# Will this change to a Trainium2 kernel pass its check?

The kernel runs 3 model parts in a row (gpt2xl, stablelm, starcoder3) on the 8 cores of one Trainium2 chip. It is written with Tile and Bass and kept as a source tree under src/, which a build step joins into one file. The check builds it, runs it in the instruction-level simulator with the race detector on, and compares the outputs with a reference. The source before the change passes.

## The change

~~~diff
--- a/src/common/down.py
+++ b/src/common/down.py
@@ -4,14 +4,15 @@
 def new_part(cx, width):
     cx.parts += 1
     return cx.arena.tile("part", [128, width], BF16, cx.parts % 2)
-def partial_rows(cx, part, hid, columns, kt, weights, width, cut, at_once=1):
-    def group(lo):
+def partial_rows(cx, parts, kt, weights, width, cut):
+    def group(part, hid, columns, lo):
         engine = cx.pipeline.engine()
         copy = lambda acc: cx.nc.scalar.copy(part[:, lo : lo + cut], acc) if engine == "scalar" else cx.nc.vector.tensor_copy(part[:, lo : lo + cut], acc)
         return Group([128, cut], [(whole, [(hid[:r, k, columns], weights[k][:r, lo : lo + cut]) for k, _, r in kt])], [(engine, copy)])
-    for lo in range(0, width, cut * at_once):
-        cx.pipeline.section([group(at) for at in range(lo, min(width, lo + cut * at_once), cut)], [hid, *weights.tiles], [part])
-        yield
+    cuts = range(0, width, cut)
+    groups = [group(*p, lo) for p in parts for lo in cuts]
+    writes = [(part, len(cuts) * (i + 1)) for i, (part, _, _) in enumerate(parts)]
+    cx.pipeline.section(groups, [*{id(hid): hid for _, hid, _ in parts}.values(), *weights.tiles], writes)
 def sum_in_columns(cx, out, first, boxes, stacks, columns):
     nc = cx.nc
     for m, col, n in columns:
--- a/src/common/pipeline.py
+++ b/src/common/pipeline.py
@@ -18,7 +18,7 @@
         banks = [cx.arena.bank(self.ring, g.shape, F32) for g in groups[:depth]]
         done = {}
         with cx.tc.tile_critical(name="pipeline", done=done):
-            count, last = dict.fromkeys(self.emptied, 0), []
+            count, last, counts = dict.fromkeys(self.emptied, 0), [], []
             for i, g in enumerate(groups):
                 bank = banks[i % depth]
                 if i >= depth:
@@ -36,10 +36,14 @@
                     count[engine] += 1
                     before, value = self.emptied[engine], count[engine]
                 last.append((engine, value))
+                counts.append(dict(count))
             done[(self.filled, len(groups))] = [*reads, *banks]
             for engine, n in count.items():
                 if n:
-                    done[(self.emptied[engine], n)] = [*reads, *writes, *banks]
+                    done.setdefault((self.emptied[engine], n), []).extend([*reads, *banks])
+                    for tile, groups_of_it in writes:
+                        if counts[groups_of_it - 1][engine]:
+                            done.setdefault((self.emptied[engine], counts[groups_of_it - 1][engine]), []).append(tile)
     def engine(self):
         self.turn += 1
         return ("scalar", "vector")[self.turn % 2]
--- a/src/gpt2xl/mlp_down.py
+++ b/src/gpt2xl/mlp_down.py
@@ -3,11 +3,15 @@
 from src.gpt2xl.config import CHUNKS, D, DOWN_CUT, FF_OWN, KT, OWN, own_span
 from src.gpt2xl.oproj import split_rows
 from src.stablelm import config as stablelm
-def tile(cx, st, name, j, at_once=4):
-    at = 128 * (j - CHUNKS[name][0])
-    part = down.new_part(cx, D)
-    yield from down.partial_rows(cx, part, st.hid[name], slice(at, at + 128), ktiles(FF_OWN), st.wdn, D, DOWN_CUT, at_once)
-    cx.ex.scatter_rows(cx.ex.boxes[f"part{j}"], part)
+def tiles(cx, st, name, js):
+    hid, parts = st.hid[name], []
+    for j in js:
+        at = 128 * (j - CHUNKS[name][0])
+        parts.append((down.new_part(cx, D), hid, slice(at, at + 128)))
+    down.partial_rows(cx, parts, ktiles(FF_OWN), st.wdn, D, DOWN_CUT)
+    for j, (part, _, _) in zip(js, parts):
+        cx.ex.scatter_rows(cx.ex.boxes[f"part{j}"], part)
+    yield
 def finish(cx, st, name, js):
     nc, o, n = cx.nc, OWN * js[0], OWN * len(js)
     own = slice(o, o + n)
--- a/src/gpt2xl/mlp_up.py
+++ b/src/gpt2xl/mlp_up.py
@@ -15,7 +15,7 @@
         return Group([128, 8, n], [(whole, [(st.wup[k][:, 128 * m : 128 * m + 128], box[:, :, k, :]) for k, _ in KP])], [("scalar", gelu)])
     groups = [group(m) for m in range(6)]
     for n_groups in sections:
-        cx.pipeline.section(groups[:n_groups], [*st.wup.tiles, box, cx.vec.table("b_up")], [hid])
+        cx.pipeline.section(groups[:n_groups], [*st.wup.tiles, box, cx.vec.table("b_up")], [(hid, n_groups)])
         del groups[:n_groups]
         yield
 def local(cx, st, name):
--- a/src/schedule.py
+++ b/src/schedule.py
@@ -67,7 +67,7 @@
         plan3.key_loads(cx, st3)
         cache.start(cx, st3)
         keys = cache.run(cx, st3)
-        run_stages(mlp_down.tile(cx, st, "A", 0), mlp_down.tile(cx, st, "A", 1), mlp_up.local(cx, st, "B"))
+        run_stages(mlp_down.tiles(cx, st, "A", (0, 1)), mlp_up.local(cx, st, "B"))
         steps(keys, 3)
         up, finish = mlp_up.chunk(cx, st, "B", (2, 1, 3)), mlp_down.finish(cx, st, "A", (0, 1))
         weave(up, finish)
@@ -111,16 +111,17 @@
     run_stages(norm, project, mlp_up.local(cx, st, "A"))
     plan2.gate_up_loads(cx, st2, (3,), after=gate(cx))
 def third_layer(cx, st, st2, st3):
+    tile = lambda j: mlp_down.tiles(cx, st, "B", (j,))
+    run_stages(tile(2))
     norm = norm3.run(cx, st3, st.y0[0])
     steps(norm, 1)
     plan3.value_loads(cx, st3, after=gate(cx))
     plan3.o_loads(cx, st3)
     output = output2.run(cx, st2, st.rows["A"])
     weave((norm, 3), part(output, 2))
-    run_stages(norm3.residual(cx, st3), qkv3.run(cx, st3), output, mlp_down.tile(cx, st, "B", 2))
-    run_stages(mlp_down.tile(cx, st, "B", 3))
-    weave((chain(scores.queries(cx, st3), scores.new_keys(cx, st3), scores.run(cx, st3)), 3), mlp_down.tile(cx, st, "B", 4, 2))
-    run_stages(mlp_down.tile(cx, st, "B", 5), mlp_down.finish(cx, st, "B", (2, 3)))
+    run_stages(norm3.residual(cx, st3), qkv3.run(cx, st3), output, tile(3))
+    weave((chain(scores.queries(cx, st3), scores.new_keys(cx, st3), scores.run(cx, st3)), 3), tile(4))
+    run_stages(tile(5), mlp_down.finish(cx, st, "B", (2, 3)))
     run_stages(mix.run(cx, st3), mlp_down.finish(cx, st, "B", (4, 5)))
     run_stages(mix.columns(cx, st3), oproj3.run(cx, st3))
 def tiles(cx, boxes):
--- a/src/stablelm/down.py
+++ b/src/stablelm/down.py
@@ -3,11 +3,11 @@
 from src.stablelm.config import D, DOWN_CUT, KT_HID
 def run(cx, st, boxes):
     st.part = [down.new_part(cx, D), down.new_part(cx, D)]
-    for j, part in enumerate(st.part):
-        yield from down.partial_rows(cx, part, st.hid, slice(128 * j, 128 * j + 128), KT_HID, st.wdn, D, DOWN_CUT, 4)
-        if j == 0:
-            for name, rows in zip(boxes, (slice(1, 33, 2), slice(33, 49, 2))):
-                cx.ex.gather_rows(cx.ex.boxes[name], part[rows, :])
+    parts = [(part, st.hid, slice(128 * j, 128 * j + 128)) for j, part in enumerate(st.part)]
+    down.partial_rows(cx, parts, KT_HID, st.wdn, D, DOWN_CUT)
+    for name, rows in zip(boxes, (slice(1, 33, 2), slice(33, 49, 2))):
+        cx.ex.gather_rows(cx.ex.boxes[name], st.part[0][rows, :])
+    yield
 def scatter(cx, st):
     for j, part in enumerate(st.part):
         cx.ex.scatter_rows(cx.ex.boxes[f"d2_{j}"], part)
--- a/src/stablelm/gate_up.py
+++ b/src/stablelm/gate_up.py
@@ -19,6 +19,6 @@
         silu = lambda acc: nc.scalar.activation(act[rows], acc[rows, 0], ACT.Silu)
         times = lambda acc: nc.vector.tensor_tensor(st.hid[rows, m, :TOKENS], act[rows], up(acc), ALU.mult)
         return Group([128, 2, TOKENS], fill, [("scalar", silu), ("vector", times)])
-    cx.pipeline.section([group(m) for m in range(6)], [*st.parts, st.hT], [st.hid, *acts])
+    cx.pipeline.section([group(m) for m in range(6)], [*st.parts, st.hT], [(t, 6) for t in (st.hid, *acts)])
     yield
 
~~~

## Review

How does a section of src/common/pipeline.py wait on banks, how are emptied and filled counts set, and which tiles does done list?

~~~text
$ cat -n src/common/pipeline.py | sed -n '1,60p'
1	from dataclasses import dataclass, field
2	from src.common.context import F32
3	@dataclass
4	class Group:
5	    shape: list
6	    fill: list
7	    stages: list = field(default_factory=list)
8	class Pipeline:
9	    def __init__(self, cx, ring="acc"):
10	        self.cx, self.ring = cx, ring
11	        self.filled = cx.tc.alloc_semaphore("filled")
12	        self.emptied = {e: cx.tc.alloc_semaphore("emptied_" + e) for e in ("scalar", "vector")}
13	        self.turn = 0
14	    def section(self, groups, reads, writes):
15	        cx, nc = self.cx, self.cx.nc
16	        depth = len(cx.arena.rings[self.ring])
17	        assert all(g.shape == groups[0].shape for g in groups)
18	        banks = [cx.arena.bank(self.ring, g.shape, F32) for g in groups[:depth]]
19	        done = {}
20	        with cx.tc.tile_critical(name="pipeline", done=done):
21	            count, last = dict.fromkeys(self.emptied, 0), []
22	            for i, g in enumerate(groups):
23	                bank = banks[i % depth]
24	                if i >= depth:
25	                    engine, value = last[i - depth]
26	                    nc.tensor.wait_ge(self.emptied[engine], value)
27	                for part, pairs in g.fill:
28	                    pairs = list(pairs)
29	                    for k, (lhsT, rhs) in enumerate(pairs):
30	                        mm = nc.tensor.matmul(part(bank), lhsT, rhs, start=k == 0, stop=k == len(pairs) - 1)
31	                mm.then_inc(self.filled, 1)
32	                before, value = self.filled, i + 1
33	                for engine, issue in g.stages:
34	                    getattr(nc, engine).wait_ge(before, value)
35	                    issue(bank).then_inc(self.emptied[engine], 1)
36	                    count[engine] += 1
37	                    before, value = self.emptied[engine], count[engine]
38	                last.append((engine, value))
39	            done[(self.filled, len(groups))] = [*reads, *banks]
40	            for engine, n in count.items():
41	                if n:
42	                    done[(self.emptied[engine], n)] = [*reads, *writes, *banks]
43	    def engine(self):
44	        self.turn += 1
45	        return ("scalar", "vector")[self.turn % 2]
46	def whole(bank):
47	    return bank
~~~

The change moves tile 2 of chunk B ahead of norm3 in third_layer. What do lines 76 to 150 of src/schedule.py show of the layers and their order?

~~~text
$ cat -n src/schedule.py | sed -n '76,150p'
76	        norm = norm2.run(cx, st2, st.y0)
77	        steps(norm, 1)
78	        plan2.down_loads(cx, st2, after=gate(cx))
79	        plan3.query_loads(cx, st3)
80	        plan3.key_value_loads(cx, st3)
81	        run_stages(norm, gate_up.run(cx, st2))
82	        qkv3.rotation(cx, st3)
83	        run_stages(down2.run(cx, st2, ("spec16", "spec8")))
84	        down2.scatter(cx, st2)
85	        cx.ex.open(tiles(cx, BOXES3) | {"y0_rest": gathered[:], "y1_gathered": gathered1[:]}, plan.LATE_PUSHES + plan2.LATE_PUSHES + plan3.PUSHES)
86	        third_layer(cx, st, st2, st3)
87	    cx.ex.close()
88	def first_half(cx, st, st2, st3, vectors):
89	    a, b, c = STEPS
90	    statistics = ln1.statistics(cx, st)
91	    steps(statistics, 1)
92	    cx.vec.turn(cx, vectors[0])
93	    run_stages(ln1.normalize(cx, st, a), ln1.columns(cx, st, a, "quad"))
94	    qkv.third_head(cx, st)
95	    run_stages(statistics)
96	    vectors += [cx.vec.load(cx, f"vec{i + 1}", v(cx)) for i, v in enumerate((plan.late_vectors, plan2.vectors, plan3.vectors))]
97	    weave(qkv.chunk(cx, st, a), (chain(ln1.normalize(cx, st, ("own", *b)), ln1.columns(cx, st, "own", "odd"), ln1.columns(cx, st, b, "odd")), 2))
98	    second = chain(head24.project(cx, st), ln1.normalize(cx, st, c), ln1.columns(cx, st, c, "odd"), ln1.residual(cx, st))
99	    weave(qkv.chunk(cx, st, b), (attention.tiles(cx, st, a), 2), (second, 2))
100	    weave(qkv.chunk(cx, st, c), (attention.tiles(cx, st, b), 2))
101	    plan.down_loads(cx, st)
102	    plan2.gate_up_loads(cx, st2, (0, 1, 2))
103	    for v in vectors[1:]:
104	        cx.vec.turn(cx, v)
105	    ln2.start(cx, st)
106	    mlp_up.start(cx, st)
107	    weave(attention.tiles(cx, st, c, "turns"), chain(head24.attend(cx, st), oproj.chunk(cx, st, "A")))
108	    norm, project = ln2.chunk(cx, st, "A"), oproj.chunk(cx, st, "B")
109	    steps(norm, 4)
110	    steps(project, 1)
111	    run_stages(norm, project, mlp_up.local(cx, st, "A"))
112	    plan2.gate_up_loads(cx, st2, (3,), after=gate(cx))
113	def third_layer(cx, st, st2, st3):
114	    norm = norm3.run(cx, st3, st.y0[0])
115	    steps(norm, 1)
116	    plan3.value_loads(cx, st3, after=gate(cx))
117	    plan3.o_loads(cx, st3)
118	    output = output2.run(cx, st2, st.rows["A"])
119	    weave((norm, 3), part(output, 2))
120	    run_stages(norm3.residual(cx, st3), qkv3.run(cx, st3), output, mlp_down.tile(cx, st, "B", 2))
121	    run_stages(mlp_down.tile(cx, st, "B", 3))
122	    weave((chain(scores.queries(cx, st3), scores.new_keys(cx, st3), scores.run(cx, st3)), 3), mlp_down.tile(cx, st, "B", 4, 2))
123	    run_stages(mlp_down.tile(cx, st, "B", 5), mlp_down.finish(cx, st, "B", (2, 3)))
124	    run_stages(mix.run(cx, st3), mlp_down.finish(cx, st, "B", (4, 5)))
125	    run_stages(mix.columns(cx, st3), oproj3.run(cx, st3))
126	def tiles(cx, boxes):
127	    return {n: cx.arena.tile("box_" + n, s, *(t or [BF16])) for n, (s, _, _, *t) in boxes.items()}
128	def shape_bytes(shape, dtype=BF16):
129	    size = dtype_bytes(dtype)
130	    for n in shape[1:]:
131	        size *= n
132	    return size
~~~

The part tiles leave through scatter_rows and gather_rows of cx.ex. What do lines 1 to 80 of src/common/exchange.py show of who reads the part and in which order pushes go?

~~~text
$ cat -n src/common/exchange.py | sed -n '1,80p'
1	from src.common.context import CORES
2	class Exchange:
3	    def __init__(self, cx):
4	        self.cx, self.boxes, self.opened, self.used = cx, {}, None, 0
5	    def open(self, boxes, pushes):
6	        self.close()
7	        self.boxes.update(boxes)
8	        self.opened = self.cx.tc.collective(replica_groups=[list(range(CORES))], shared_outs=list(boxes.values()), sems=pushes)
9	        self.cc, self.used = self.opened.__enter__(), 0
10	    def close(self):
11	        if self.opened:
12	            self.opened.__exit__(None, None, None)
13	    def push(self, dst, src, pattern, mode, **sizes):
14	        sem = self.cc.sems[self.used]
15	        self.used += 1
16	        inc = self.cc.remote_dma_broadcast_einops(dst, src, remote_sem=sem, sizes=sizes or None, **{mode: pattern})
17	        self.cc.wait_inc(sem, inc, acquire=[dst])
18	    def scatter_rows(self, dst, src):
19	        self.push(dst, src, "R (S a) c -> S (R a) c", "rearrange", S=CORES, a=src.shape[0] // CORES)
20	    def scatter_side(self, dst, src):
21	        self.push(dst, src, "R (S a) c -> S a R c", "rearrange", S=CORES, a=src.shape[0] // CORES)
22	    def gather_rows(self, dst, src):
23	        self.push(dst, src, "R a c -> S (R a) c", "repeat")
24	    def gather_side(self, dst, src):
25	        self.push(dst, src, "R a c -> S a R c", "repeat")
~~~

The section of pipeline.py gives banks, reads and writes to tile_critical through done. Hazards to settle: the early count of part 0, part slot 1 reuse, banks, and the moved tile 2. Which pages of docs describe done?

~~~text
$ grep -rnE 'done=|tile_critical|critical' docs
(library or docs, not printed)
~~~

Which lines give the part, hid and box regions of gpt2xl?

~~~text
$ grep -rnE '"part|"hidB|part\{|BOXES|PUSHES|d2_' src
src/starcoder3/plan.py:20:EARLY_BOXES = {"spec16": ([128, Y1], "l2n", "l3a"), "spec8": ([64, Y1], "l2n", "l3a")}
src/starcoder3/plan.py:21:BOXES = {"q3": ([24, OWN_COLS], "l3a", "l3b"), "kv3": ([1, 3, 2, 8, 32], "l3a", "l3c"), "m3": ([24, 8, OWN_COLS], "l3a", "l3c"),
src/starcoder3/plan.py:23:EARLY_PUSHES, PUSHES = 2, 2 + 1 + 1
src/schedule.py:18:BOXES2 = plan2.BOXES | plan3.EARLY_BOXES
src/schedule.py:19:BOXES3 = plan.LATE_BOXES | plan3.BOXES
src/schedule.py:20:ALL_BOXES = plan.BOXES | plan.MIDDLE_BOXES | BOXES2 | BOXES3
src/schedule.py:30:        boxes = [Region("box_" + n, shape_bytes(s, *t), a, b) for n, (s, a, b, *t) in ALL_BOXES.items()]
src/schedule.py:53:    cx.ex.open(tiles(cx, plan.BOXES), plan.PUSHES)
src/schedule.py:61:        cx.ex.open(tiles(cx, plan.MIDDLE_BOXES), plan.MIDDLE_PUSHES)
src/schedule.py:75:        cx.ex.open(tiles(cx, BOXES2), plan2.PUSHES + plan3.EARLY_PUSHES)
src/schedule.py:85:        cx.ex.open(tiles(cx, BOXES3) | {"y0_rest": gathered[:], "y1_gathered": gathered1[:]}, plan.LATE_PUSHES + plan2.LATE_PUSHES + plan3.PUSHES)
src/common/down.py:6:    return cx.arena.tile("part", [128, width], BF16, cx.parts % 2)
src/gpt2xl/plan.py:20:    Region("hidA", 3072, "ob", "dn"), Region("hidB", 6144, "mlpB", "l3c"), Region("hidL", 384, "attn", "l3c"),
src/gpt2xl/plan.py:21:    Region("part", 4096, "dn", "l3c", 2), Region("xd", 4992, "attn", "l3c"),
src/gpt2xl/plan.py:28:BOXES = {"stats1": ([128, 6, 2], "ln1", "qkv", F32), "kv24": ([96, 8, 128], "ln1", "attn"), "mix": ([128, 8, QKV], "ln1", "attn"), "h2A": ([128, 8, 13, 32], "ln1", "ob")}
src/gpt2xl/plan.py:29:MIDDLE_BOXES = {"stats2": ([128, 2, 2], "ob", "l2n", F32), "h2B": ([128, 8, 13, 64], "ob", "mlpB"), **{f"part{j}": ([128, D], "ob", "dn") for j in (0, 1)},
src/gpt2xl/plan.py:31:LATE_BOXES = {f"part{j}": ([128, D], "l3a", "l3c") for j in range(2, 6)}
src/gpt2xl/plan.py:32:PUSHES, MIDDLE_PUSHES, LATE_PUSHES = 1 + 1 + 6 + 1, 1 + 2 + 2 + 1, 8
src/gpt2xl/mlp_down.py:10:    cx.ex.scatter_rows(cx.ex.boxes[f"part{j}"], part)
src/gpt2xl/mlp_down.py:16:    boxes = [(cx.ex.boxes[f"part{j}"], OWN * i) for i, j in enumerate(js)]
src/stablelm/down.py:13:        cx.ex.scatter_rows(cx.ex.boxes[f"d2_{j}"], part)
src/stablelm/output.py:8:    boxes = [(cx.ex.boxes[f"d2_{j}"], 16 * j) for j in (0, 1)]
src/stablelm/plan.py:13:BOXES = {"d2_0": ([128, D], "l2n", "l3c"), "d2_1": ([128, D], "l2n", "l3c")}
src/stablelm/plan.py:14:PUSHES, LATE_PUSHES = 2, 2
~~~

The docs grep pointed to programming-models/02-tile.md lines 118 to 160 for done. What rules hold for two counts of one semaphore, for tiles under several keys and for the waits of increments?

~~~text
$ cat -n docs/trainium-docs/programming-models/02-tile.md | sed -n '116,172p'
(library or docs, not printed)
~~~

Tile 2 now stands ahead of norm3.run. Which rings, boxes and tiles does src/starcoder3/norm.py use?

~~~text
$ cat -n src/starcoder3/norm.py | sed -n '1,60p'
1	from src.common import down, evac, mm, norms
2	from src.common.context import ALU, BF16, F32
3	from src.stablelm.config import COLUMNS, y0_columns
4	from src.starcoder3.config import D, EPS, KT, OWN_COLS, TOKENS, Y1
5	def run(cx, st, y0):
6	    nc, c = cx.nc, cx.consts
7	    x = cx.arena.bank("acc", [128, 16, TOKENS], F32)
8	    residual = lambda m: [(y0[0:48, col : col + n], c.ident[0:48, 1:48:2], slice(base, base + n)) for col, n, base in y0_columns(m)]
9	    boxes = [(cx.ex.boxes["spec16"], 0), (cx.ex.boxes["spec8"], 16)]
10	    down.sum_in_columns(cx, x, residual, boxes, [c.stack16, c.stack8], COLUMNS)
11	    st.x = cx.arena.tile("x3T", [128, 16, TOKENS], BF16)
12	    evac.copy(cx, st.x, x, act=False)
13	    yield
14	    st.h = cx.arena.tile("h3T", [128, 24, TOKENS], BF16)
15	    work = cx.arena.tile("ln3_c", [128, 16, TOKENS], F32)
16	    yield from norms.columns(cx, st.h, st.x, work, KT, D, EPS, cx.vec("g3", 0, 24), cx.vec("b3", 0, 24), "ln3")
17	def residual(cx, st):
18	    nc = cx.nc
19	    turned = cx.arena.bank("wide", [TOKENS, Y1], BF16)
20	    for m, col, n in COLUMNS:
21	        mm.transpose(cx, turned[:, col : col + n], st.x[:, m, :])
22	    rows = cx.arena.tile("x3r", [TOKENS, D], BF16)
23	    evac.copy(cx, rows[:, :Y1], turned)
24	    evac.copy(cx, rows[:, Y1:], turned[:, : D - Y1])
25	    st.xo = cx.arena.tile("x3o", [TOKENS, OWN_COLS], F32)
26	    nc.vector.tensor_tensor(st.xo, rows[:, cx.own(0, OWN_COLS, OWN_COLS)], st.bo, ALU.add)
27	    yield
~~~

A section takes its banks from ring acc, and so does norm. Which lines take a bank from which ring?

~~~text
$ grep -rnE '\.bank\(|"acc"|"pair"|"turns"|ring' src
src/starcoder3/mix.py:5:    mix = cx.arena.bank("mix", [128, PAIRS, GROUP], F32)
src/starcoder3/mix.py:8:        turned = cx.arena.bank("wide", [128, BLOCKS, rows], BF16)
src/starcoder3/mix.py:13:        last = cx.arena.bank("tr", [1, rows], BF16)
src/starcoder3/mix.py:25:    turned = cx.arena.bank("tr", [24, 3, HEAD], BF16)
src/starcoder3/mix.py:34:    turned = cx.arena.bank("tr", [128, 3, 8, 24], BF16)
src/starcoder3/norm.py:7:    x = cx.arena.bank("acc", [128, 16, TOKENS], F32)
src/starcoder3/norm.py:19:    turned = cx.arena.bank("wide", [TOKENS, Y1], BF16)
src/starcoder3/cache.py:9:        turned = cx.arena.bank("wide", [128, BLOCKS, 128], BF16)
src/starcoder3/scores.py:5:    turned = cx.arena.bank("tr", [128, 3, 24], BF16)
src/starcoder3/scores.py:16:    acc = cx.arena.bank("tr", [128, PAIRS], F32)
src/starcoder3/scores.py:22:    acc = cx.arena.bank("tr", [128, PAIRS], F32)
src/starcoder3/scores.py:30:        s = cx.arena.bank("triple", [128, KEYS], F32)
src/starcoder3/qkv.py:14:    acc = cx.arena.bank("mix", [128, 4, TOKENS], F32)
src/starcoder3/qkv.py:24:    turned = cx.arena.bank("acc", [TOKENS, 448], F32)
src/starcoder3/oproj.py:6:    acc = cx.arena.bank("mix", [128, 3, TOKENS], F32)
src/starcoder3/oproj.py:14:    turned = cx.arena.bank("acc", [TOKENS, 3, HEAD], F32)
src/schedule.py:16:RINGS = {"acc": [(0, 1), (1, 1)], "tr": [(2, 1)], "turns": [(2, 1), (1, 1)], "mix": [(3, 1)], "wide": [(4, 2), (6, 2)], "half": [(4, 1), (6, 1)],
src/schedule.py:17:         "quad": [(4, 1), (5, 1), (6, 1), (7, 1)], "odd": [(5, 1), (7, 1)], "triple": [(4, 3)], "pair": [(0, 2)]}
src/schedule.py:107:    weave(attention.tiles(cx, st, c, "turns"), chain(head24.attend(cx, st), oproj.chunk(cx, st, "A")))
src/common/down.py:25:    turned = cx.arena.bank("wide", [n, out.shape[1]], BF16)
src/common/arena.py:41:    def __init__(self, tc, stack, regions, phases, rings):
src/common/arena.py:46:        self.rings, self.turn, self.made = rings, dict.fromkeys(rings, 0), 0
src/common/arena.py:56:    def bank(self, ring, shape, dtype):
src/common/arena.py:57:        runs = self.rings[ring]
src/common/arena.py:58:        first, count = runs[self.turn[ring] % len(runs)]
src/common/arena.py:59:        self.turn[ring] += 1
src/common/arena.py:63:        assert size <= count * BANK_BYTES, (ring, shape)
src/common/arena.py:65:        return self.psum.tile(list(shape), dtype, offset=first * BANK_BYTES, name=f"{ring}_{self.made}", tag=f"{ring}_{self.made}")
src/common/stream.py:7:        self.ring = [cx.tc.alloc_semaphore(f"stream{i}") for i in range(RING)]
src/common/stream.py:9:        sem = self.ring[self.loads % RING]
src/common/consts.py:47:        turned = cx.arena.bank("tr", [128, n // 2], F32)
src/common/pipeline.py:9:    def __init__(self, cx, ring="acc"):
src/common/pipeline.py:10:        self.cx, self.ring = cx, ring
src/common/pipeline.py:16:        depth = len(cx.arena.rings[self.ring])
src/common/pipeline.py:18:        banks = [cx.arena.bank(self.ring, g.shape, F32) for g in groups[:depth]]
src/common/norms.py:32:def rows_to_columns(cx, out, tiles, pieces, gain, bias, ring, reuse=()):
src/common/norms.py:39:        turned = cx.arena.bank(ring, [128, len(ks), tokens], BF16)
src/common/norms.py:61:    total = arena.bank("odd", [128, n], F32)
src/common/norms.py:70:    var = arena.bank("odd", [128, n], F32)
src/build.py:6:module's names by string (globals(), getattr on a module), assignments to another module's names.
(64 lines in all)
~~~

Values of done count from the section entry, and tiles under several keys need all of them; an increment waits for the previous section's full count. The kernel side of done requires true values. The groups per part depend on the width and cut. What are D, DOWN_CUT and KT_HID of stablelm and gpt2xl, and how is ktiles built?

~~~text
$ grep -rnE '^D\b|^D,|DOWN_CUT|KT_HID|def ktiles|CHUNKS|return \[\(k|TOKENS =|TOKENS,|, D =|Y1' src
src/starcoder3/norm.py:4:from src.starcoder3.config import D, EPS, KT, OWN_COLS, TOKENS, Y1
src/starcoder3/norm.py:19:    turned = cx.arena.bank("wide", [TOKENS, Y1], BF16)
src/starcoder3/norm.py:22:    rows = cx.arena.tile("x3r", [TOKENS, D], BF16)
src/starcoder3/norm.py:23:    evac.copy(cx, rows[:, :Y1], turned)
src/starcoder3/norm.py:24:    evac.copy(cx, rows[:, Y1:], turned[:, : D - Y1])
src/starcoder3/norm.py:25:    st.xo = cx.arena.tile("x3o", [TOKENS, OWN_COLS], F32)
src/starcoder3/config.py:1:TOKENS, D, OWN_COLS, Y1 = 24, 3072, 384, 2048
src/starcoder3/plan.py:4:from src.starcoder3.config import BLOCKS, D, HEAD, KEYS, OWN_COLS, PAIRS, TOKENS, Y1
src/starcoder3/plan.py:20:EARLY_BOXES = {"spec16": ([128, Y1], "l2n", "l3a"), "spec8": ([64, Y1], "l2n", "l3a")}
src/starcoder3/plan.py:44:    st.bo = cx.arena.tile("bo3", [TOKENS, OWN_COLS], BF16)
src/starcoder3/qkv.py:24:    turned = cx.arena.bank("acc", [TOKENS, 448], F32)
src/starcoder3/qkv.py:28:    rows = cx.arena.tile("q3r", [TOKENS, 448], BF16)
src/starcoder3/oproj.py:14:    turned = cx.arena.bank("acc", [TOKENS, 3, HEAD], F32)
src/starcoder3/oproj.py:17:    y = cx.arena.tile("y2o", [TOKENS, OWN_COLS], BF16)
src/common/context.py:12:def ktiles(n):
src/common/context.py:13:    return [(k, 128 * k, min(128, n - 128 * k)) for k in range(-(-n // 128))]
src/gpt2xl/config.py:2:TOKENS, D, HEAD, FF = 768, 1600, 64, 6400
src/gpt2xl/config.py:9:CHUNKS = {"A": (0, 1), "B": (2, 3, 4, 5)}
src/gpt2xl/config.py:13:ROW_CHUNKS = [(400 * i, 400 * i + 400) for i in range(4)]
src/gpt2xl/config.py:15:DOWN_CUT = 400
src/gpt2xl/config.py:17:    js = CHUNKS[chunk]
src/gpt2xl/config.py:20:    js = CHUNKS[chunk]
src/gpt2xl/plan.py:5:from src.gpt2xl.config import CHUNKS, D, FF_LOCAL, FF_OWN, LAST_HEAD, QKV, own_span, span
src/gpt2xl/plan.py:25:    *(Region("ln2" + c + s, n * own_span(c)[1] * 13, *LN2_PHASES[c]) for c in CHUNKS for s, n in (("_t", 4), ("_sq", 2))),
src/gpt2xl/plan.py:26:    *(Region("ln2" + c + s, 4 * own_span(c)[1], *LN2_PHASES[c]) for c in CHUNKS for s in ("_mean", "_rstd", "_bits")),
src/gpt2xl/mlp_down.py:3:from src.gpt2xl.config import CHUNKS, D, DOWN_CUT, FF_OWN, KT, OWN, own_span
src/gpt2xl/mlp_down.py:7:    at = 128 * (j - CHUNKS[name][0])
src/gpt2xl/mlp_down.py:9:    yield from down.partial_rows(cx, part, st.hid[name], slice(at, at + 128), ktiles(FF_OWN), st.wdn, D, DOWN_CUT, at_once)
src/gpt2xl/mlp_down.py:27:        norms.share_row_stats(cx, rows, stablelm.ROW_CHUNKS, stablelm.EPS, cx.ex.boxes["stats2"], 1)
src/gpt2xl/ln1.py:3:from src.gpt2xl.config import D, EPS, KT, OWN, PIECES, ROW_CHUNKS, STEPS, TILES
src/gpt2xl/ln1.py:21:    st.stats |= zip(first, norms.row_stats(cx, [st.x[j] for j in first], ROW_CHUNKS, EPS, 0)[1])
src/gpt2xl/ln1.py:25:    st.stats["own"] = norms.share_row_stats(cx, st.x["own"], ROW_CHUNKS, EPS, box, 2)
src/stablelm/down.py:3:from src.stablelm.config import D, DOWN_CUT, KT_HID
src/stablelm/down.py:7:        yield from down.partial_rows(cx, part, st.hid, slice(128 * j, 128 * j + 128), KT_HID, st.wdn, D, DOWN_CUT, 4)
src/stablelm/norm.py:3:from src.stablelm.config import PIECES, REPEATS, TOKENS, Y0
src/stablelm/config.py:2:TOKENS, D, FF_OWN, EPS = 192, 2048, 704, 1e-6
src/stablelm/config.py:4:ROW_CHUNKS = [(400 * i, 400 * i + 400) for i in range(4)] + [(0, D - Y0)]
src/stablelm/config.py:7:KT_HID = ktiles(FF_OWN)
src/stablelm/config.py:9:DOWN_CUT = 512
src/stablelm/output.py:3:from src.stablelm.config import COLUMNS, D, TOKENS, y0_columns
(41 lines in all)
~~~

Both widths give four groups: 1600 by 400 and 2048 by 512. The push of part2 is now the first push after the late collective is opened. Which lines of lib/concourse/tile.py order a send after the readiness of its boxes and define wait_inc?

~~~text
$ grep -rnE 'def (wait_inc|remote_dma_broadcast|collective|__enter__|_ready|_signal)|acquire|in the order|same order|shared_outs' lib/concourse/tile.py
(library or docs, not printed)
~~~

The listing pointed to lib/concourse/tile.py 727 to 810. What does wait_inc demand of the order of sends and acquired boxes?

~~~text
$ cat -n lib/concourse/tile.py | sed -n '727,800p'
(library or docs, not printed)
~~~

The first late pushes before the change came from the norm to qkv path. What pushes does src/starcoder3/qkv.py make, and are its banks closed before it yields?

~~~text
$ cat -n src/starcoder3/qkv.py | sed -n '1,50p'
1	from src.common import evac, mm
2	from src.common.context import ALU, BF16, F32
3	from src.starcoder3.config import HEAD, OWN_COLS, TOKENS
4	def rotation(cx, st):
5	    nc, ident = cx.nc, cx.consts.ident
6	    sgn = cx.arena.tile("sgn", [128, 1], F32)
7	    nc.vector.tensor_copy(sgn, cx.vec("sin"))
8	    nc.vector.tensor_scalar_mul(sgn[64:128], sgn[64:128], -1.0)
9	    st.rot = cx.arena.tile("rot", [128, 128], BF16)
10	    nc.vector.tensor_scalar_mul(st.rot, ident, cx.vec("cos"))
11	    for a, b in ((slice(0, 64), slice(64, 128)), (slice(64, 128), slice(0, 64))):
12	        nc.vector.scalar_tensor_tensor(st.rot[:, a], ident[:, b], sgn, st.rot[:, a], ALU.mult, ALU.add)
13	def run(cx, st):
14	    acc = cx.arena.bank("mix", [128, 4, TOKENS], F32)
15	    qT = cx.arena.tile("q3T", [128, 3, TOKENS], BF16)
16	    kvT = cx.arena.tile("kv3T", [64, TOKENS], BF16)
17	    for h in range(3):
18	        mm.accumulate(cx, acc[:, h], [(st.wq[k][:, HEAD * h : HEAD * h + HEAD], st.h[:, k, :]) for k in range(24)])
19	        evac.shift(cx, qT[:, h], acc[:, h], cx.vec("bq3", h))
20	        yield
21	    mm.accumulate(cx, acc[0:64, 3], [(st.wkv[k].rearrange("p i c -> p (i c)"), st.h[:, k, :]) for k in range(24)])
22	    evac.shift(cx, kvT, acc[0:64, 3], cx.vec("bkv3")[0:64])
23	    yield
24	    turned = cx.arena.bank("acc", [TOKENS, 448], F32)
25	    for h in range(3):
26	        cx.nc.tensor.matmul(turned[:, HEAD * h : HEAD * h + HEAD], qT[:, h], st.rot, start=True, stop=True)
27	    cx.nc.tensor.matmul(turned[:, OWN_COLS:], kvT, cx.consts.ident[0:64, 0:64], start=True, stop=True)
28	    rows = cx.arena.tile("q3r", [TOKENS, 448], BF16)
29	    evac.copy(cx, rows, turned)
30	    cx.ex.scatter_rows(cx.ex.boxes["q3"], rows[:, :OWN_COLS])
31	    cx.ex.push(cx.ex.boxes["kv3"], rows[:, OWN_COLS:], "R (S t u) (i c) -> S u t i R c", "rearrange", S=8, t=3, u=1, i=2, c=32)
32	    yield
~~~

The token lines place a collective's transfers in program order on Pool; qkv.py takes its acc bank at line 24 and reads it out at line 29 ahead of its yield. Does the changed kernel pass the check?

## Verdict

1. The change releases each part at its own count, joins two tiles in one section, and moves tile 2 ahead of norm3.
2. Early count: widths 1600/400 and 2048/512 give four groups. Engines alternate (pipeline.py 43-45), so part 0 is listed at scalar 2 and vector 2, part 1 at 4 and 4. Tile's page says a tile under several keys needs all, and counts run on from section to section, so a reader's threshold is unambiguous. Before, the reader waited for its section's last counts.
3. Other writes: hid (n_groups) and hid2 with acts (6) keep their final counts; reads and banks stay at the last values.
4. Banks: eight groups use two banks; the matmul waits for the copy two groups back (pipeline.py 24-26). The acc users read in norm and qkv3 finish with their bank before yielding.
5. Part slots: new_part keeps its order. Tile 2 takes slot 1 after down2's part 0, read by two gathers and the d2_0 scatter; Tile likely adds those waits, since the sends were traced earlier and use no local_sem.
6. Push order: part2 becomes the first late push on each core. Its box starts at l3a and the collective is already open; Pool keeps token order, and no read line makes the copies of tile 2 depend on norm3.
7. The largest risk is two listed values of one semaphore; the page allows it by the wording of its rules ("the largest listed value"), not explicitly. The internals of Tile and of the ready signal stay open, weighed as small.

Forecast: passes.

## The check

~~~text
tile_stack_gpt2xl_stablelm_starcoder3.py: 38 modules, 1361 lines
Relative error of output 0 in the simulator: 3.837e-03
Relative error of output 1 in the simulator: 5.464e-03
Relative error of output 2 in the simulator: 6.046e-03
1 passed
~~~

## What the pass rests on

The check passed, with errors between 3.8e-03 and 6.1e-03, and a pass does not show why. Does safety rest on each part being listed only at the count of its own last copy, and what happens if down.py lists it one group earlier?

The count len(cuts) * (i + 1) of src/common/down.py makes a part finished only when all four of its copies have incremented their semaphores. With one group less, the engine of the fourth copy is listed one increment too low, so the send of the part is not ordered after the write of its last columns, 1200 to 1600 in the gpt2xl layer and 1536 to 2048 in the stablelm layer. The race detector should report a send that reads a part beside that copy.

~~~diff
--- a/src/common/down.py
+++ b/src/common/down.py
@@ -11,7 +11,7 @@
         return Group([128, cut], [(whole, [(hid[:r, k, columns], weights[k][:r, lo : lo + cut]) for k, _, r in kt])], [(engine, copy)])
     cuts = range(0, width, cut)
     groups = [group(*p, lo) for p in parts for lo in cuts]
-    writes = [(part, len(cuts) * (i + 1)) for i, (part, _, _) in enumerate(parts)]
+    writes = [(part, len(cuts) * (i + 1) - 1) for i, (part, _, _) in enumerate(parts)]
     cx.pipeline.section(groups, [*{id(hid): hid for _, hid, _ in parts}.values(), *weights.tiles], writes)
 def sum_in_columns(cx, out, first, boxes, stacks, columns):
     nc = cx.nc
~~~

Data race: the build should accept the lower counts, and the race detector should name a RaceCondition between the fourth copy into a part tile and the remote send that reads it, likely at part 0 of chunk A.

~~~text
tile_stack_gpt2xl_stablelm_starcoder3.py: 38 modules, 1361 lines
E   concourse.bass_interp.WorkerRaceCondition: Worker process crashed during simulation: 1 (exit code 1), 3 (exit code 1), 8 (exit code 1)
E   Worker 1 raised bass_rust.RaceCondition: Single-core race (core 0)
E   READ(part_288_2013) without proper synchronization with prior op WRITE(part_288_2013) which is Activation instruction #87, but this READ is only synchronized with Activation instructions through #86.
E   Prior Instruction I-2052 : ACT TensorCopy wait:S[filled]>=10 out=[dt.bfloat16@part_288_2013_set+1200:[[1600, 128], [1, 400]]] in=[dt.float32@acc_291_2016_set:[[400, 128], [1, 400]]]  update:S[emptied_scalar]++1 layer=timed_kernel
E   Current Instruction I-2095 :  PL RemoteDMABroadcastHostgenTriggerAnt wait:S[DMAHOSTGEN1_88]>=48 out=[dt.bfloat16@box_part0_260_1788_set:[[1600, 128], [1, 1600]]] in=[dt.bfloat16@part_288_2013_set:[[1600, 128], [1, 1600]]] contiguous_bytes=3200 remote_sem=129 remote_sem_name=collective_1_88 local_sem_update=SyncUpdate(sync_type='semaphore', id=142, ant_name='DMAHOSTGEN0_88', update_mode='sem-add-imm', update_value=16, update_reg=None) src_stride_d=4194304 src_stride_i=262144 src_stride_j=0 dst_stride_s=4194304 dst_stride_i=262144 dst_stride_j=0 dim_i=16 dim_j=1 dst_shared=False cce=0 cce_dtype=0 replica_group_size=8 port_peer_only=False  layer=timed_kernel
E   Prior WRITE AP: PhysicalAccessPattern(ap=[[1600, 128], [1, 400]], offset=1200, dtype=dt.bfloat16, dynamic_ap_info=None, memref='part_288_2013', memsetref='part_288_2013_set', shape_register=None, bass_ap=None)
E   Current READ AP: PhysicalAccessPattern(ap=[[1600, 16], [1, 1600]], offset=0, dtype=dt.bfloat16, dynamic_ap_info=None, memref='part_288_2013', memsetref='part_288_2013_set', shape_register=None, bass_ap=None)
E   Shadow view of prior WRITE:1564
E   Shadow view of current READ:1609
E   Prior Instruction Traceback:
E     File "test_sim_stack_gpt2xl_stablelm_starcoder3.py", line 1161, in test_tile_stack_gpt2xl_stablelm_starcoder3
E       _rtest()
E     File "test_sim_stack_gpt2xl_stablelm_starcoder3.py", line 867, in test_tile_stack_gpt2xl_stablelm_starcoder3
E       _ret = tile_stack_gpt2xl_stablelm_starcoder3_kernel(tc, ins, outs)
E     File "src/main.py:7, in tile_stack_gpt2xl_stablelm_starcoder3_kernel
E       schedule__run(tc, ins, outs)
E     File "src/schedule.py:33, in schedule__run
E       schedule__layers(cx)
E     File "src/schedule.py:70, in schedule__layers
E       common_weave__run(gpt2xl_mlp_down__tiles(cx, st, "A", (0, 1)), gpt2xl_mlp_up__local(cx, st, "B"))
E     File "src/common/weave.py:19, in common_weave__run
E       for _ in s:
E     File "src/gpt2xl/mlp_down.py:11, in gpt2xl_mlp_down__tiles
E       common_down__partial_rows(cx, parts, common_context__ktiles(gpt2xl_config__FF_OWN), st.wdn, gpt2xl_config__D, gpt2xl_config__DOWN_CUT)
E     File "src/common/down.py:15, in common_down__partial_rows
E       cx.pipeline.section(groups, [*{id(hid): hid for _, hid, _ in parts}.values(), *weights.tiles], writes)
E     File "src/common/pipeline.py:35, in section
E       issue(bank).then_inc(self.emptied[engine], 1)
E     File "src/common/down.py:10, in <lambda>
E       copy = lambda acc: cx.nc.scalar.copy(part[:, lo : lo + cut], acc) if engine == "scalar" else cx.nc.vector.tensor_copy(part[:, lo : lo + cut], acc)
E   Current Instruction Traceback:
E     File "test_sim_stack_gpt2xl_stablelm_starcoder3.py", line 1161, in test_tile_stack_gpt2xl_stablelm_starcoder3
E       _rtest()
E     File "test_sim_stack_gpt2xl_stablelm_starcoder3.py", line 867, in test_tile_stack_gpt2xl_stablelm_starcoder3
E       _ret = tile_stack_gpt2xl_stablelm_starcoder3_kernel(tc, ins, outs)
E     File "src/main.py:7, in tile_stack_gpt2xl_stablelm_starcoder3_kernel
E       schedule__run(tc, ins, outs)
E     File "src/schedule.py:33, in schedule__run
E       schedule__layers(cx)
E     File "src/schedule.py:70, in schedule__layers
...
E     File "concourse/bass.py", line 830, in remote_dma_broadcast_einops
E   caused by RuntimeError: in instruction I-2095: OpDebugInfo(OpDebugInfoData { op_name: None, tensorizer_id: None, filename: Some("tile_stack_gpt2xl_stablelm_starcoder3.py"), lineno: Some(168), bass_funcname: Some("common_exchange__Exchange.push"), kernel_name: Some("test_tile_stack_gpt2xl_stablelm_starcoder3:timed_kernel"), 
E   (The other workers' errors are in this exception's `raised`, and on stderr.)
1 failed
~~~

## Why

In src/common/pipeline.py, section now lists each part tile in done at the counts of emptied_scalar and emptied_vector after that part's last group, counted from the section entry; src/common/down.py gives that group as len(cuts) * (i + 1). The changed kernel passed. With the number one lower, the build went through and the race detector raised RaceCondition on core 0: the remote send into box_part0 read part_288_2013, whose columns 1200 to 1600 were written by Activation instruction #87, while the send was synchronized only through #86. The runs do not isolate the moved tile 2, the shared banks or the reuse of the part slots. In these runs, the kernels that passed listed each part at counts that included its last copy, and the one that listed it one group earlier raced on that copy.

Read before the verdict: src/common/pipeline.py:1-60, src/schedule.py:76-150, src/common/exchange.py:1-80, docs/trainium-docs/programming-models/02-tile.md:116-172, src/starcoder3/norm.py:1-60, lib/concourse/tile.py:727-800, src/starcoder3/qkv.py:1-50.
